# Will this change to a Trainium2 kernel pass its check?

The kernel runs 3 model parts in a row (whispe, codegen350, persimmon) on the 8 cores of one Trainium2 chip. It is written with Tile and Bass and kept as a source tree under src/, which a build step joins into one file. The check builds it, runs it in the instruction-level simulator with the race detector on, and compares the outputs with a reference. The source before the change passes.

## The change

~~~diff
--- a/src/common/ownnorm.py
+++ b/src/common/ownnorm.py
@@ -13,12 +13,13 @@
     @property
     def r(self):
         return slice(*self.rows)
-def dve_stats(k, o):
+def dve_stats(k, o, halves=(0, 1)):
     st = k.t[o.scratch + "_st"]
-    k.dve.wait_ge(k.s["ln_x"], 2 * o.u + 1)
-    k.dve.bn_stats(st[o.r, 0:6], k.bank[o.x[0]][o.r, :])
-    k.dve.wait_ge(k.s["ln_x"], 2 * o.u + 2)
-    k.dve.bn_stats(st[o.r, 6:12], k.bank[o.x[1]][o.r, :]).then_inc(k.s["ln_st"], 1)
+    for i in halves:
+        k.dve.wait_ge(k.s["ln_x"], 2 * o.u + 1 + i)
+        stats = k.dve.bn_stats(st[o.r, 6 * i:6 * i + 6], k.bank[o.x[i]][o.r, :])
+        if i:
+            stats.then_inc(k.s["ln_st"], 1)
 def dve_moments(k, o):
     mv, ve = k.t[o.scratch + "_mv"], k.t[o.scratch + "_ve"]
     k.dve.wait_ge(k.s["ln_st"], o.u + 1)
--- a/src/common/softmax.py
+++ b/src/common/softmax.py
@@ -5,9 +5,10 @@
     return tuple(f"{c.p}_{x}" for x in COUNTS)
 def first_run(c, b):
     return sum(len(r) for r in c.runs[:b])
-def pe_scores(k, c, n):
+def pe_scores(k, c, n, part=slice(None)):
     m, count = c.tiles[n], len(c.pieces[n])
-    for r, (h, k0, k1) in enumerate(c.pieces[n]):
+    for r in range(count)[part]:
+        h, k0, k1 = c.pieces[n][r]
         i = count * n + r
         if i >= len(c.sbanks):
             k.pe.wait_ge(k.s[c.p + "_mx"], i - len(c.sbanks) + 1)
--- a/src/persimmon/up.py
+++ b/src/persimmon/up.py
@@ -2,17 +2,25 @@
 from src.common.types import ACT, ALU
 from src.persimmon.config import HIDDEN
 BANKS = (6, 7, 4, 5)
-SEMS = ("u3_gb", "u3_mm", "u3_rl", "u3_sq")
+ON_ACT = (1, 3, 5, 7)
+SEMS = ("u3_gb", "u3_ga", "u3_mm", "u3_rl", "u3_sq")
 REMOTE = ("r_e6a", "r_e6b")
-def dve_gain(k):
-    vf, g, b = k.t["vf"], COL["persimmon_g_m"], COL["persimmon_b_m"]
-    for c in range(8):
-        if c % 4 == 0:
-            k.dve.wait_ge(k.s["r_e6" + "ab"[c // 4]], 16)
-        src = k.t["nall3"][:, :, c, :].rearrange("p r (m i) -> p m r i", m=2)
-        for n in (c, 8 + c):
-            out = k.t["hT3"][:, n].rearrange("p (m r i) -> p m r i", m=2, r=8)
-            k.dve.tensor_scalar(out, src, vf[:, g + n:g + n + 1], vf[:, b + n:b + n + 1], ALU.mult, ALU.add).then_inc(k.s["u3_gb"], 1)
+def _ends(k, c, s):
+    vf, n = k.t["vf"], 8 * s + c
+    src = k.t["nall3"][:, :, c, :].rearrange("p r (m i) -> p m r i", m=2)
+    out = k.t["hT3"][:, n].rearrange("p (m r i) -> p m r i", m=2, r=8)
+    g, b = COL["persimmon_g_m"] + n, COL["persimmon_b_m"] + n
+    return out, src, vf[:, g:g + 1], vf[:, b:b + 1]
+def gain(k, c):
+    if c % 4 == 0:
+        k.dve.wait_ge(k.s["r_e6" + "ab"[c // 4]], 16)
+    for s in (0,) if c in ON_ACT else (0, 1):
+        out, src, g, b = _ends(k, c, s)
+        k.dve.tensor_scalar(out, src, g, b, ALU.mult, ALU.add).then_inc(k.s["u3_gb"], 1)
+def act_gain(k, c):
+    k.act.wait_ge(k.s["r_e6" + "ab"[c // 4]], 16)
+    out, src, g, b = _ends(k, c, 1)
+    k.act.activation(out, src, ACT.Identity, bias=b, scale=g).then_inc(k.s["u3_ga"], 1)
 def pe(k, tile):
     out = k.bank[BANKS[tile % 4]][:, 0:256]
     if tile == 0:
@@ -25,8 +33,10 @@
         k.pe.wait_ge(k.s["u3_sq"], tile - 3)
     for x in range(16):
         n = 8 * (x % 2) + x // 2
-        if tile == 0:
-            k.pe.wait_ge(k.s["u3_gb"], x + 1)
+        if tile == 0 and x % 2 and x // 2 in ON_ACT:
+            k.pe.wait_ge(k.s["u3_ga"], ON_ACT.index(x // 2) + 1)
+        elif tile == 0:
+            k.pe.wait_ge(k.s["u3_gb"], x + 1 - x // 4)
         mm = k.pe.matmul(out, k.t[f"wu3{n // 4}"][:, n % 4, tile::HIDDEN], k.t["hT3"][:, n], start=x == 0, stop=x == 15)
     mm.then_inc(k.s["u3_mm"], 1)
 def act_relu(k, tile):
--- a/src/schedule/first.py
+++ b/src/schedule/first.py
@@ -36,8 +36,8 @@
         n1.pool_rstd(k, m)
     consts.pool_shape(k)
     o1.pool_deal(k, 0)
+    own.pool_rstd(k, o1.NORM[0])
     o1.pool_deal(k, 1)
-    own.pool_rstd(k, o1.NORM[0])
     own.pool_gather_halves(k, o1.NORM[0], "e20", "hall10")
     consts.pool_columns(k)
     own.pool_rstd(k, o1.NORM[1])
@@ -73,10 +73,11 @@
     q1.dve_values(k, 1)
     a1.dve_blocks(k)
     u0, u1 = o1.NORM
+    own.dve_stats(k, u0, (0,))
     a1.dve_norm(k, 4)
+    own.dve_stats(k, u0, (1,))
+    own.dve_moments(k, u0)
     a1.dve_norm(k, 5)
-    own.dve_stats(k, u0)
-    own.dve_moments(k, u0)
     own.dve_scale(k, u0)
     own.dve_lift(k, u0)
     o1.dve_low(k, 0)
@@ -119,8 +120,8 @@
     a1.act_blocks(k)
     u0, u1 = o1.NORM
     a1.act_lift(k, 4)
+    own.act_keep(k, u0)
     a1.act_lift(k, 5)
-    own.act_keep(k, u0)
     own.act_scale(k, u0)
     own.act_lift(k, u0)
     for i in (0, 1):
@@ -167,15 +168,21 @@
     k.pe.wait_ge(k.s["q1_ev"], 8)
     k.pe.wait_ge(k.s["q1_pad"], 5)
     a1.pe_blocks(k)
-    a1.pe_logits(k)
-    o1.pe_open(k, 0)
+    k.pe.wait_ge(k.s["a1_mx"], 24)
+    for a in range(6):
+        a1.pe_logits(k, a)
+        if a in (1, 3):
+            o1.pe_open(k, 0, a // 2)
+        else:
+            warm.pe(k, 1, 2)
+    o1.pe_half(k, 0, 0)
     a1.pe_mix(k, 4)
+    o1.pe_half(k, 0, 1)
     a1.pe_turn(k, 4)
-    o1.pe_half(k, 0, 0)
     a1.pe_mix(k, 5)
+    for i in (0, 1):
+        o1.pe_open(k, 1, i)
     a1.pe_turn(k, 5)
-    o1.pe_half(k, 0, 1)
-    o1.pe_open(k, 1)
     o1.pe_half(k, 1, 0)
     own.pe_turn(k, o1.NORM[0])
     o1.pe_half(k, 1, 1)
@@ -235,14 +242,17 @@
     a2.pe_first_scores(k)
     k.pe.wait_ge(k.s["da"], 6)
     k.pe.wait_ge(k.s["db"], 6)
-    mlp.pe_up(k, m2.FFN, 2)
+    mlp.pe_up(k, m2.FFN, 2, 0)
     a2.pe_rows(k, 0)
-    for a in range(4):
-        a2.pe_logits(k, 0, a)
-        if a in (1, 3):
-            a2.pe_scores(k, 2 + a // 2)
+    a2.pe_scores(k, 2)
+    mlp.pe_up(k, m2.FFN, 2, 1)
+    a2.pe_logits(k, 0, 0)
+    a2.pe_scores(k, 3)
+    a2.pe_logits(k, 0, 1)
+    mlp.pe_up(k, m2.FFN, 3, 0)
+    a2.pe_logits(k, 0, 2)
+    a2.pe_logits(k, 0, 3)
     a2.pe_rows(k, 1)
-    mlp.pe_up(k, m2.FFN, 3, 0)
     a2.pe_mix(k, 0)
     for a in (0, 1):
         a2.pe_logits(k, 1, a)
@@ -252,9 +262,10 @@
     a2.pe_turn(k, 1)
     for n in (2, 3):
         a2.pe_mix(k, n)
+        warm.pe(k, 1, 2)
         a2.pe_turn(k, n)
     k.pe.wait_ge(k.s["w7"], 16)
-    k.pe.wait_ge(k.s["a2_lf"], 4)
+    k.pe.wait_ge(k.s["a2_lf"], 2)
     for q in (6, 7):
         m2.pe_down(k, q)
 def emit(k, loads):
--- a/src/schedule/second.py
+++ b/src/schedule/second.py
@@ -6,49 +6,52 @@
 from src.schedule.common import end
 from src.whispe import finish as f1
 def pool(k):
-    for q in (8, 9):
-        mlp.pool_part(k, q, f"e5{m2.PIECES[q][0]}", f"land2{m2.PIECES[q][0]}")
+    mlp.pool_part(k, 8, "e50", "land20")
     own.pool_rstd(k, f2.HAND3)
+    mlp.pool_part(k, 9, "e51", "land21")
     own.pool_gather_halves(k, f2.HAND3, "e6", "nall3")
     k.pool.wait_ge(k.s["r_e6b"], 16)
     f1.pool_collect(k, 1)
     for j in (1, 0):
         f2.pool_collect(k, j)
 def dve(k):
-    for q in (8, 9):
-        mlp.dve_part(k, q, m2.PIECES[q][1][1])
+    mlp.dve_part(k, 8, m2.PIECES[8][1][1])
     own.dve_stats(k, f2.HAND3)
     own.dve_moments(k, f2.HAND3)
     own.dve_scale(k, f2.HAND3)
+    mlp.dve_part(k, 9, m2.PIECES[9][1][1])
     own.dve_lift(k, f2.HAND3)
     f1.dve_rows(k)
     f2.dve_rows(k)
-    u3.dve_gain(k)
+    for c in range(8):
+        u3.gain(k, c)
     for tile in range(8):
         u3.dve_square(k, tile)
 def act(k):
-    for q in (8, 9):
-        mlp.act_part(k, q, m2.PIECES[q][1][0])
+    mlp.act_part(k, 8, m2.PIECES[8][1][0])
     own.act_keep(k, f2.HAND3)
     own.act_scale(k, f2.HAND3)
+    mlp.act_part(k, 9, m2.PIECES[9][1][0])
     own.act_lift(k, f2.HAND3)
     f1.act_rows(k)
     f2.act_rows(k)
+    for c in u3.ON_ACT:
+        u3.act_gain(k, c)
     for tile in range(8):
         u3.act_relu(k, tile)
 def pe(k):
-    for q in (8, 9):
-        m2.pe_down(k, q)
+    m2.pe_down(k, 8)
     f2.pe_residual(k, 1)
     f2.pe_sum(k, 1)
+    m2.pe_down(k, 9)
+    own.pe_turn(k, f2.HAND3)
     k.pe.wait_ge(k.s["da"], 10)
     k.pe.wait_ge(k.s["db"], 10)
     f1.pe_residual(k, 1)
     f1.pe_sum(k, 1)
-    own.pe_turn(k, f2.HAND3)
     f2.pe_residual(k, 0)
     f2.pe_sum(k, 0)
-    warm.pe(k, 8, 1)
+    warm.pe(k, 4, 1)
     for tile in range(8):
         u3.pe(k, tile)
 def emit(k, loads):
--- a/src/whispe/attention.py
+++ b/src/whispe/attention.py
@@ -10,12 +10,15 @@
     for b in (0, 1):
         sm.pe_scores(k, C, 2 * b + 2)
         sm.pe_rows(k, C, b)
+        if b == 0:
+            warm.pe(k, 1, 5)
+        sm.pe_scores(k, C, 2 * b + 3, slice(0, 2))
         for a in range(6):
             sm.pe_logits(k, C, b, a)
-            if b and a == 1:
-                sm.pe_mix(k, C, 0)
-            if a == 2:
-                sm.pe_scores(k, C, 2 * b + 3)
+            if a == 1:
+                sm.pe_scores(k, C, 2 * b + 3, slice(2, 4))
+                if b:
+                    sm.pe_mix(k, C, 0)
             if b and a == 3:
                 sm.pe_turn(k, C, 0)
                 sm.pe_mix(k, C, 1)
@@ -25,11 +28,8 @@
         if n == 2:
             sm.pe_rows(k, C, 2)
         sm.pe_turn(k, C, n)
-def pe_logits(k):
-    k.pe.wait_ge(k.s["a1_mx"], 24)
-    for a in range(6):
-        sm.pe_logits(k, C, 2, a)
-        warm.pe(k, 1, 2)
+def pe_logits(k, a):
+    sm.pe_logits(k, C, 2, a)
 def pe_mix(k, n):
     sm.pe_mix(k, C, n)
 def pe_turn(k, n):
--- a/src/whispe/outproj.py
+++ b/src/whispe/outproj.py
@@ -13,17 +13,15 @@
 def pool_deal(k, g):
     k.pool.wait_ge(k.s["a1_lf"], 6 if g else 4)
     deal(k, f"e1{g}", k.t[f"mixR1{g}"][:], k.t[f"mixT1{g}"][:])
-def pe_open(k, g):
-    r = slice(*ROWS[g])
-    if g == 0:
+def pe_open(k, g, i):
+    r, out, cols = slice(*ROWS[g]), k.bank[4 * g + i], slice(512 * i, 512 * i + 512)
+    if g == 0 and i == 0:
         k.pe.wait_ge(k.s["xo"], 48)
         k.pe.wait_ge(k.s["c_ld1"], 16 * 6)
-    else:
+    if g == 1 and i == 0:
         k.pe.wait_ge(k.s["a1_ex"], 18)
-    for i in (0, 1):
-        out, cols = k.bank[4 * g + i][r, :], slice(512 * i, 512 * i + 512)
-        k.pe.matmul(out, k.t["ones"][0:1, 0:OWN[g]], k.t["bo"][:, cols], start=True, stop=False)
-        k.pe.matmul(out, k.t["ident"][0:r.stop, r], k.t["xo"][0:r.stop, cols], start=False, stop=False)
+    k.pe.matmul(out[r, :], k.t["ones"][0:1, 0:OWN[g]], k.t["bo"][:, cols], start=True, stop=False)
+    k.pe.matmul(out[r, :], k.t["ident"][0:r.stop, r], k.t["xo"][0:r.stop, cols], start=False, stop=False)
 def pe_half(k, g, i):
     r, cols = slice(*ROWS[g]), slice(512 * i, 512 * i + 512)
     if g == 0 and i == 0:
@@ -34,10 +32,6 @@
     for c in range(8):
         mm = k.pe.matmul(k.bank[4 * g + i][r, :], k.t[f"mixR1{g}"][:, c], k.t[f"wo1{c // 4}"][:, c % 4, cols], start=False, stop=c == 7)
     mm.then_inc(k.s["ln_x"], 1)
-def pe(k, g):
-    pe_open(k, g)
-    pe_half(k, g, 0)
-    pe_half(k, g, 1)
 def dve_low(k, g):
     r = slice(*ROWS[g])
     k.dve.wait_ge(k.s["ln_nc"], g + 1)
~~~

## Review

The change reorders PE, vector, activation and pool work, mainly in src/schedule/first.py and src/schedule/second.py, and splits the out-projection opening, the statistics and the gain. The first question is which files src/ holds, so that each semaphore and bank can be followed to its definition.

~~~text
$ wc -l src/*
     1 src/NAME
   112 src/bringup/base.py
    98 src/bringup/l1.py
   115 src/bringup/l2.py
    63 src/bringup/l3.py
   206 src/build.py
    32 src/codegen350/attention.py
    32 src/codegen350/config.py
    34 src/codegen350/finish.py
    13 src/codegen350/mlp.py
    29 src/codegen350/plan.py
    53 src/codegen350/qkv.py
    27 src/codegen350/tables.py
    40 src/common/arena.py
    65 src/common/consts.py
     9 src/common/ctx.py
    12 src/common/exchange.py
    68 src/common/mlp.py
    76 src/common/ownnorm.py
    38 src/common/plan.py
     9 src/common/sems.py
   109 src/common/softmax.py
    25 src/common/stream.py
     7 src/common/types.py
     4 src/common/warm.py
    53 src/main.py
    13 src/persimmon/config.py
    22 src/persimmon/down.py
    30 src/persimmon/finish.py
    14 src/persimmon/plan.py
    42 src/persimmon/up.py
    24 src/schedule/common.py
    39 src/schedule/ends.py
   266 src/schedule/first.py
    60 src/schedule/second.py
    31 src/schedule/third.py
    61 src/whispe/attention.py
    36 src/whispe/config.py
    42 src/whispe/finish.py
    28 src/whispe/fold.py
     9 src/whispe/mlp.py
    63 src/whispe/norm_in.py
    46 src/whispe/outproj.py
    49 src/whispe/plan.py
    45 src/whispe/qkv.py
  2250 total
~~~

The listing gave src/schedule/first.py as 266 lines. This read of its middle part asks in which order vector, activation and tensor engine code stands between lines 81 and 160 before the change.

~~~text
$ cat -n src/schedule/first.py | sed -n '81,160p'
81	    own.dve_lift(k, u0)
82	    o1.dve_low(k, 0)
83	    own.dve_stats(k, u1)
84	    own.dve_moments(k, u1)
85	    mlp.dve_gain(k, m1.FFN[0])
86	    own.dve_scale(k, u1)
87	    own.dve_lift(k, u1)
88	    o1.dve_low(k, 1)
89	    for q in range(4):
90	        mlp.dve_part(k, q, m1.BANKS[q][1])
91	        if q == 1:
92	            mlp.dve_gain(k, m1.FFN[1])
93	    q2.dve_pads(k)
94	    own.dve_stats(k, HAND2)
95	    own.dve_moments(k, HAND2)
96	    own.dve_scale(k, HAND2)
97	    own.dve_lift(k, HAND2)
98	    mlp.dve_part(k, 4, m1.BANKS[4][1])
99	    mlp.dve_gain(k, m2.FFN)
100	    mlp.dve_part(k, 5, m1.BANKS[5][1])
101	    for n in (0, 1):
102	        q2.dve_products(k, n)
103	    q2.dve_values(k)
104	    a2.dve(k)
105	    for q in (6, 7):
106	        mlp.dve_part(k, q, m2.PIECES[q][1][1])
107	def act(k):
108	    consts.act_early(k)
109	    n1.act_scale(k, 1)
110	    n1.lift(k, 0)
111	    n1.act_scale(k, 2)
112	    n1.act_scale(k, 3)
113	    n1.lift(k, 2)
114	    fold.act(k)
115	    n1.act_scale(k, 4)
116	    n1.lift(k, 4)
117	    q1.act_evacuate(k, 0)
118	    q1.act_evacuate(k, 1)
119	    a1.act_blocks(k)
120	    u0, u1 = o1.NORM
121	    a1.act_lift(k, 4)
122	    a1.act_lift(k, 5)
123	    own.act_keep(k, u0)
124	    own.act_scale(k, u0)
125	    own.act_lift(k, u0)
126	    for i in (0, 1):
127	        tb.act_turned(k, i)
128	    own.act_keep(k, u1)
129	    tb.act_tables(k)
130	    own.act_scale(k, u1)
131	    own.act_lift(k, u1)
132	    for tile in range(4):
133	        mlp.act_gelu(k, m1.FFN[0], tile)
134	    for q in range(4):
135	        mlp.act_part(k, q, m1.BANKS[q][0])
136	    for tile in (0, 1):
137	        mlp.act_gelu(k, m1.FFN[1], tile)
138	    own.act_keep(k, HAND2)
139	    own.act_scale(k, HAND2)
140	    own.act_lift(k, HAND2)
141	    for tile in (2, 3):
142	        mlp.act_gelu(k, m1.FFN[1], tile)
143	    for q in (4, 5):
144	        mlp.act_part(k, q, m1.BANKS[q][0])
145	    q2.act_values(k)
146	    for n in (0, 1):
147	        q2.act_turned(k, n)
148	    sm.act_preload(k)
149	    a2.act(k)
150	    for tile in range(4):
151	        mlp.act_gelu(k, m2.FFN, tile)
152	    for q in (6, 7):
153	        mlp.act_part(k, q, m2.PIECES[q][1][0])
154	def pe(k):
155	    k.pe.wait_ge(k.s["c_pool"], 12)
156	    n1.pe_turn(k, 0)
157	    consts.pe_columns(k)
158	    for m in (1, 2, 3):
159	        n1.pe_turn(k, m)
160	    fold.pe(k)
~~~

This read of src/common/softmax.py asks which waits guard scores, rows and logits.

~~~text
$ cat -n src/common/softmax.py | sed -n '1,80p'
1	from src.common.types import ACT, ALU, AX, BF
2	COUNTS = ("sc", "mx", "nm", "rw", "re", "lg", "ex", "av", "rc", "mn", "tr", "lf")
3	SCALE = 0.125
4	def sems(c):
5	    return tuple(f"{c.p}_{x}" for x in COUNTS)
6	def first_run(c, b):
7	    return sum(len(r) for r in c.runs[:b])
8	def pe_scores(k, c, n):
9	    m, count = c.tiles[n], len(c.pieces[n])
10	    for r, (h, k0, k1) in enumerate(c.pieces[n]):
11	        i = count * n + r
12	        if i >= len(c.sbanks):
13	            k.pe.wait_ge(k.s[c.p + "_mx"], i - len(c.sbanks) + 1)
14	        rows, bank = slice(64 * h, 64 * h + 64), k.bank[c.sbanks[i % len(c.sbanks)]]
15	        q, keys = k.t[f"q{c.layer}{h}"], k.t[f"k{c.layer}{h}"]
16	        mm = k.pe.matmul(bank[:, 0:k1 - k0], q[rows, 128 * m:128 * m + 128], keys[rows, k0:k1], start=True, stop=not c.causal)
17	        if c.causal:
18	            mm = k.pe.matmul(bank[:, k1 - k0 - 128:k1 - k0], k.t["ident"][:], k.t["mask"][:], start=False, stop=True)
19	        mm.then_inc(k.s[c.p + "_sc"], 1)
20	def dve_max(k, c, n):
21	    count, nm = len(c.pieces[n]), k.t[c.p + "_nm"]
22	    for r, (h, k0, k1) in enumerate(c.pieces[n]):
23	        i = count * n + r
24	        k.dve.wait_ge(k.s[c.p + "_sc"], i + 1)
25	        src = k.bank[c.sbanks[i % len(c.sbanks)]][:, 0:k1 - k0]
26	        if c.parts == 1:
27	            k.dve.tensor_reduce(nm[:, n, h:h + 1], src, AX.X, ALU.max, negate=True).then_inc(k.s[c.p + "_mx"], 1)
28	        else:
29	            mx = k.t[c.p + "_mx"]
30	            k.dve.tensor_reduce(mx[:, n, h, r // 2:r // 2 + 1], src, AX.X, ALU.max).then_inc(k.s[c.p + "_mx"], 1)
31	    if c.parts == 2:
32	        k.dve.wait_ge(k.s[c.p + "_mx"], count * (n + 1))
33	        k.dve.tensor_reduce(nm[:, n], k.t[c.p + "_mx"][:, n], AX.X, ALU.max, negate=True).then_inc(k.s[c.p + "_nm"], 1)
34	def pe_rows(k, c, b):
35	    r0 = first_run(c, b)
36	    bank, nm = k.bank[c.lbanks[r0 % 2]], k.t[c.p + "_nm"]
37	    if c.parts == 1:
38	        k.pe.wait_ge(k.s[c.p + "_mx"], len(c.pieces[0]) * (2 * b + 2))
39	    else:
40	        k.pe.wait_ge(k.s[c.p + "_nm"], 2 * b + 2)
41	    if r0 >= 2:
42	        k.pe.wait_ge(k.s[c.p + "_ex"], r0 - 1)
43	    for u in (0, 1):
44	        for h in (0, 1):
45	            pad = 64 - 64 * h
46	            mm = k.pe.matmul(bank[pad:pad + 1, 128 * u:128 * u + 128], nm[:, 2 * b + u, h:h + 1], k.t["ident"][:], start=True, stop=True)
47	    mm.then_inc(k.s[c.p + "_rw"], 1)
48	def act_rows(k, c, b):
49	    bank, j = k.bank[c.lbanks[first_run(c, b) % 2]], c.blocks[b]
50	    k.act.wait_ge(k.s[c.p + "_rw"], b + 1)
51	    for h in (0, 1):
52	        pad = slice(64 - 64 * h, 65 - 64 * h)
53	        k.act.copy(k.t[f"q{c.layer}{h}"][pad, 256 * j:256 * j + 256], bank[pad, 0:256]).then_inc(k.s[c.p + "_re"], 1)
54	def pe_logits(k, c, b, a):
55	    r, j = first_run(c, b) + a, c.blocks[b]
56	    h, tiles = c.runs[b][a]
57	    bank, q, keys = k.bank[c.lbanks[r % 2]], k.t[f"q{c.layer}{h}"], k.t[f"k{c.layer}{h}"]
58	    if a == 0:
59	        k.pe.wait_ge(k.s[c.p + "_re"], 2 * b + 2)
60	    elif r >= 2:
61	        k.pe.wait_ge(k.s[c.p + "_ex"], r - 1)
62	    at = 0
63	    for kt, _, q0, w, masked in tiles:
64	        q1 = 256 * j + q0
65	        mm = k.pe.matmul(bank[:, at:at + w], keys[:, 128 * kt:128 * kt + 128], q[:, q1:q1 + w], start=True, stop=not masked)
66	        if masked:
67	            mm = k.pe.matmul(bank[:, at:at + 128], k.t["ident"][:], k.t["maskT"][:], start=False, stop=True)
68	        at += w
69	    mm.then_inc(k.s[c.p + "_lg"], 1)
70	def act_exp(k, c, b, a):
71	    r = first_run(c, b) + a
72	    h, tiles = c.runs[b][a]
73	    width, col = sum(t[3] for t in tiles), tiles[0][1]
74	    if b >= 2 and a == 0:
75	        k.act.wait_ge(k.s[c.p + "_av"], 2 * b - 2)
76	    k.act.wait_ge(k.s[c.p + "_lg"], r + 1)
77	    k.act.activation(k.t[f"pT{c.layer}{b % 2}"][:, h, col:col + width], k.bank[c.lbanks[r % 2]][:, 0:width], ACT.Exp, scale=SCALE).then_inc(k.s[c.p + "_ex"], 1)
78	def pe_mix(k, c, n):
79	    b = n // 2
80	    pT, v, bank = k.t[f"pT{c.layer}{b % 2}"], k.t[f"v{c.layer}"], k.bank[c.mbank]
~~~

Lines 11 to 14 showed score slots guarded by the _mx count and lines 58 to 61 logits banks guarded by _re and _ex. This read of the rest asks how pe_mix, pe_turn, norm and lift are guarded.

~~~text
$ cat -n src/common/softmax.py | sed -n '78,109p'
78	def pe_mix(k, c, n):
79	    b = n // 2
80	    pT, v, bank = k.t[f"pT{c.layer}{b % 2}"], k.t[f"v{c.layer}"], k.bank[c.mbank]
81	    k.pe.wait_ge(k.s[c.p + "_ex"], first_run(c, b + 1))
82	    if n:
83	        k.pe.wait_ge(k.s[c.p + "_mn"], n)
84	    for h in (0, 1):
85	        for kt in c.keys[n]:
86	            p = c.column(n, kt)
87	            mm = k.pe.matmul(bank[:, 128 * h:128 * h + 65], pT[:, h, p:p + 128], v[:, kt, h, 0:65], start=kt == 0, stop=kt == c.keys[n][-1])
88	    mm.then_inc(k.s[c.p + "_av"], 1)
89	def dve_norm(k, c, n):
90	    bank, rc = k.bank[c.mbank][:, 0:256].rearrange("p (h e) -> p h e", h=2), k.t[c.p + "_rc"]
91	    k.dve.wait_ge(k.s[c.p + "_av"], n + 1)
92	    k.dve.reciprocal(rc[:, n], bank[:, :, 64]).then_inc(k.s[c.p + "_rc"], 1)
93	    if n >= 2:
94	        k.dve.wait_ge(k.s[c.p + "_tr"], n - 1)
95	    k.dve.wait_ge(k.s[c.p + "_rc"], n + 1)
96	    out = k.t[f"mix{c.layer}"][:, n % 2].rearrange("p (h e) -> p h e", h=2)
97	    k.dve.tensor_tensor(out, bank[:, :, 0:64], rc[:, n].unsqueeze(2).broadcast_to([128, 2, 64]), ALU.mult).then_inc(k.s[c.p + "_mn"], 1)
98	def pe_turn(k, c, n):
99	    k.pe.wait_ge(k.s[c.p + "_mn"], n + 1)
100	    if n:
101	        k.pe.wait_ge(k.s[c.p + "_lf"], n)
102	    k.pe.transpose(k.bank[c.tbank][:].bitcast(BF)[:, 0:128], k.t[f"mix{c.layer}"][:, n % 2], k.t["ident"][:]).then_inc(k.s[c.p + "_tr"], 1)
103	def lift(k, c, n):
104	    engine, copy = (k.dve, k.dve.tensor_copy) if c.lift_on_dve else (k.act, k.act.copy)
105	    engine.wait_ge(k.s[c.p + "_tr"], n + 1)
106	    out, pattern, sizes = c.lifted(k, n)
107	    copy(out, k.bank[c.tbank][:].bitcast(BF)[:, 0:128].rearrange(pattern, **sizes)).then_inc(k.s[c.p + "_lf"], 1)
108	def act_preload(k):
109	    k.act.activation(k.t["act0"][0:1, 0:1], k.t["half"][0:1, 0:1], ACT.Exp)
~~~

Lines 80 to 102 showed that pe_mix waits _ex and _mn and pe_turn waits _mn and _lf. This read of src/whispe/config.py asks which banks the layer's scores, logits, mix and transposes take, against banks 4*g+i of pe_open.

~~~text
$ cat -n src/whispe/config.py | sed -n '1,36p'
1	T, BLOCKS = 768, 3
2	TILES = 6
3	GROUPS = ((0, 4), (4, 6))
4	ON_DVE = (0, 5)
5	LIFT_DVE = (1, 3, 5)
6	OWN = (64, 32)
7	ROWS = ((0, 64), (64, 96))
8	_ALL = slice(None)
9	_QKV = tuple(("wqkv1", (_ALL, i), f"whispe_w_{n}", "(p k) n -> p k n", dict(p=128), (), (128, 3, 8, 128)) for i, n in enumerate("qkv"))
10	_WO = tuple((f"wo1{h}", _ALL, "whispe_w_o", "(r p) n -> p r n", dict(p=128), (_ALL, slice(4 * h, 4 * h + 4)), (128, 4, 1024)) for h in (0, 1))
11	LOADS = (
12	    (_QKV, "start", "qkv1"),
13	    (_WO[:1], "start", "out1"),
14	    (_WO[1:], "start", "out1"),
15	    ((("wu1", _ALL, "whispe_w_up", "(p k) n -> p k n", dict(p=128), (), (128, 8, 512)),), "start", "hand2"),
16	    ((("wd1", _ALL, "whispe_w_down", "(p f) n -> p f n", dict(p=128), (), (128, 4, 1024)),), "start", "hand2"),
17	)
18	class Attn:
19	    p, layer, causal = "a1", "1", False
20	    tiles = (0, 1, 2, 3, 4, 5)
21	    blocks = (0, 1, 2)
22	    parts = 2
23	    lift_on_dve = False
24	    sbanks, lbanks, mbank, tbank = (0, 1, 2, 3), (4, 5), 6, 7
25	    pieces = (((0, 0, 512), (1, 0, 512), (0, 512, 768), (1, 512, 768)),) * 6
26	    runs = tuple((h, tuple((kt, 256 * kt, 0, 256, False) for kt in (2 * a, 2 * a + 1))) for h in (0, 1) for a in (0, 1, 2))
27	    runs = (runs,) * 3
28	    keys = ((0, 1, 2, 3, 4, 5),) * 6
29	    @staticmethod
30	    def column(n, kt):
31	        return 256 * kt + 128 * (n % 2)
32	    @staticmethod
33	    def lifted(k, n):
34	        j, u = n // 2, n % 2
35	        g, at = (0, 32 * j) if j < 2 else (1, 0)
36	        return k.t[f"mixT1{g}"][:, 4 * u:4 * u + 4, at:at + 32], "p (c i) -> p c i", dict(c=4)
~~~

Line 24 showed score banks 0 to 3, logits banks 4 and 5, mix bank 6 and transpose bank 7, so pe_open(k, 0) takes score banks. This read of src/whispe/attention.py asks what order and which warm-up bank the blocks use before the change.

~~~text
$ cat -n src/whispe/attention.py | sed -n '1,61p'
1	from src.common import softmax as sm
2	from src.common import warm
3	from src.whispe.config import Attn as C
4	SEMS = sm.sems(C)
5	def pe_blocks(k):
6	    sm.pe_scores(k, C, 0)
7	    warm.pe(k, 3, 5)
8	    sm.pe_scores(k, C, 1)
9	    warm.pe(k, 3, 5)
10	    for b in (0, 1):
11	        sm.pe_scores(k, C, 2 * b + 2)
12	        sm.pe_rows(k, C, b)
13	        for a in range(6):
14	            sm.pe_logits(k, C, b, a)
15	            if b and a == 1:
16	                sm.pe_mix(k, C, 0)
17	            if a == 2:
18	                sm.pe_scores(k, C, 2 * b + 3)
19	            if b and a == 3:
20	                sm.pe_turn(k, C, 0)
21	                sm.pe_mix(k, C, 1)
22	    sm.pe_turn(k, C, 1)
23	    for n in (2, 3):
24	        sm.pe_mix(k, C, n)
25	        if n == 2:
26	            sm.pe_rows(k, C, 2)
27	        sm.pe_turn(k, C, n)
28	def pe_logits(k):
29	    k.pe.wait_ge(k.s["a1_mx"], 24)
30	    for a in range(6):
31	        sm.pe_logits(k, C, 2, a)
32	        warm.pe(k, 1, 2)
33	def pe_mix(k, n):
34	    sm.pe_mix(k, C, n)
35	def pe_turn(k, n):
36	    sm.pe_turn(k, C, n)
37	def dve_blocks(k):
38	    for n in (0, 1, 2, 3):
39	        sm.dve_max(k, C, n)
40	    for n in (0, 1):
41	        sm.dve_max(k, C, n + 4)
42	        sm.dve_norm(k, C, n)
43	    for n in (2, 3):
44	        sm.dve_norm(k, C, n)
45	def dve_norm(k, n):
46	    sm.dve_norm(k, C, n)
47	def act_blocks(k):
48	    for b in (0, 1):
49	        sm.act_rows(k, C, b)
50	        for a in range(6):
51	            sm.act_exp(k, C, b, a)
52	            if b and a == 3:
53	                sm.lift(k, C, 0)
54	    sm.lift(k, C, 1)
55	    sm.lift(k, C, 2)
56	    sm.act_rows(k, C, 2)
57	    sm.lift(k, C, 3)
58	    for a in range(6):
59	        sm.act_exp(k, C, 2, a)
60	def act_lift(k, n):
61	    sm.lift(k, C, n)
~~~

Lines 40 to 42 showed the vector order max 4, norm 0, max 5, and lines 7, 9 and 32 the warm-ups, on bank 5 in the first two and on bank 2 in the last. This read of src/common/ownnorm.py asks which waits and tiles the moved statistics, rstd, keep, turn and lift carry.

~~~text
$ cat -n src/common/ownnorm.py | sed -n '1,76p'
1	from typing import NamedTuple
2	from src.common.exchange import gather
3	from src.common.types import ACT, ALU, BF, EPS
4	SEMS = ("ln_x", "ln_st", "ln_ag", "ln_ve", "ln_pw", "ln_hi", "ln_nb", "ln_na", "ln_nc", "ln_tp", "ln_ea", "ln_eb", "ln_lo")
5	class Own(NamedTuple):
6	    u: int
7	    rows: tuple
8	    x: tuple
9	    turned: tuple
10	    keep: str
11	    own: str
12	    scratch: str
13	    @property
14	    def r(self):
15	        return slice(*self.rows)
16	def dve_stats(k, o):
17	    st = k.t[o.scratch + "_st"]
18	    k.dve.wait_ge(k.s["ln_x"], 2 * o.u + 1)
19	    k.dve.bn_stats(st[o.r, 0:6], k.bank[o.x[0]][o.r, :])
20	    k.dve.wait_ge(k.s["ln_x"], 2 * o.u + 2)
21	    k.dve.bn_stats(st[o.r, 6:12], k.bank[o.x[1]][o.r, :]).then_inc(k.s["ln_st"], 1)
22	def dve_moments(k, o):
23	    mv, ve = k.t[o.scratch + "_mv"], k.t[o.scratch + "_ve"]
24	    k.dve.wait_ge(k.s["ln_st"], o.u + 1)
25	    k.dve.bn_aggr(mv[o.r], k.t[o.scratch + "_st"][o.r]).then_inc(k.s["ln_ag"], 1)
26	    k.dve.wait_ge(k.s["ln_ag"], o.u + 1)
27	    k.dve.tensor_scalar_add(ve[o.r, 0:1], mv[o.r, 1:2], EPS).then_inc(k.s["ln_ve"], 1)
28	def pool_rstd(k, o):
29	    k.pool.wait_ge(k.s["ln_ve"], o.u + 1)
30	    rs, ve = k.t[o.scratch + "_rs"], k.t[o.scratch + "_ve"]
31	    k.pool.tensor_tensor(rs[o.r, 0:1], ve[o.r, 0:1], k.t["half"][o.r, 0:1], ALU.pow).then_inc(k.s["ln_pw"], 1)
32	def act_keep(k, o):
33	    k.act.wait_ge(k.s["ln_st"], o.u + 1)
34	    for i in (0, 1):
35	        k.act.copy(k.t[o.keep][o.r, 512 * i:512 * i + 512], k.bank[o.x[i]][o.r, :]).then_inc(k.s["ln_hi"], 1)
36	def dve_scale(k, o):
37	    mv, rs, nb = (k.t[o.scratch + x] for x in ("_mv", "_rs", "_nb"))
38	    k.dve.wait_ge(k.s["ln_pw"], o.u + 1)
39	    k.dve.tensor_scalar(nb[o.r, 0:1], mv[o.r, 0:1], rs[o.r, 0:1], -1.0, ALU.mult, ALU.mult).then_inc(k.s["ln_nb"], 1)
40	    k.dve.wait_ge(k.s["ln_hi"], 2 * o.u + 1)
41	    k.dve.tensor_scalar(k.t[o.scratch + "_n"][o.r, 0:512], k.bank[o.x[0]][o.r, :], mv[o.r, 0:1], rs[o.r, 0:1], ALU.subtract, ALU.mult).then_inc(k.s["ln_na"], 1)
42	def act_scale(k, o):
43	    if o.u:
44	        k.act.wait_ge(k.s["ln_tp"], 2 * o.u)
45	    k.act.wait_ge(k.s["ln_nb"], o.u + 1)
46	    rs, nb = k.t[o.scratch + "_rs"], k.t[o.scratch + "_nb"]
47	    k.act.activation(k.t[o.scratch + "_n"][o.r, 512:1024], k.bank[o.x[1]][o.r, :], ACT.Identity, bias=nb[o.r, 0:1], scale=rs[o.r, 0:1]).then_inc(k.s["ln_nc"], 1)
48	def pe_turn(k, o):
49	    k.pe.wait_ge(k.s["ln_na"], o.u + 1)
50	    k.pe.wait_ge(k.s["ln_nc"], o.u + 1)
51	    n, ng = k.t[o.scratch + "_n"], o.rows[1] - o.rows[0]
52	    for c in range(8):
53	        out = k.bank[o.turned[c // 4]][:].bitcast(BF)[:, ng * (c % 4):ng * (c % 4) + ng]
54	        tp = k.pe.transpose(out, n[o.r, c::8], k.t["ident"][o.r, o.r])
55	        if c % 4 == 3:
56	            tp.then_inc(k.s["ln_tp"], 1)
57	def act_lift(k, o):
58	    ng = o.rows[1] - o.rows[0]
59	    k.act.wait_ge(k.s["ln_tp"], 2 * o.u + 1)
60	    src = k.bank[o.turned[0]][:].bitcast(BF)[:, 0:4 * ng].rearrange("p (c t) -> p c t", c=4)
61	    k.act.copy(k.t[o.own][:, 0:4], src).then_inc(k.s["ln_ea"], 1)
62	def dve_lift(k, o):
63	    ng = o.rows[1] - o.rows[0]
64	    k.dve.wait_ge(k.s["ln_tp"], 2 * o.u + 2)
65	    src = k.bank[o.turned[1]][:].bitcast(BF)[:, 0:4 * ng].rearrange("p (c t) -> p c t", c=4)
66	    k.dve.tensor_copy(k.t[o.own][:, 4:8], src).then_inc(k.s["ln_eb"], 1)
67	def pool_gather(k, o, name, hall):
68	    k.pool.wait_ge(k.s["ln_ea"], o.u + 1)
69	    k.pool.wait_ge(k.s["ln_eb"], o.u + 1)
70	    gather(k, name, k.t[hall][:].rearrange("p r c t -> p r (c t)"), k.t[o.own][:].rearrange("p c t -> p (c t)"))
71	def pool_gather_halves(k, o, name, hall):
72	    n = 4 * (o.rows[1] - o.rows[0])
73	    dst, src = k.t[hall][:].rearrange("p r c t -> p r (c t)"), k.t[o.own][:].rearrange("p c t -> p (c t)")
74	    for half, lifted in enumerate(("ln_ea", "ln_eb")):
75	        k.pool.wait_ge(k.s[lifted], o.u + 1)
76	        gather(k, name + "ab"[half], dst[:, :, n * half:n * half + n], src[:, n * half:n * half + n])
~~~

Lines 16 to 47 showed _st and _mv guarded by ln_st and ln_ag, pool_rstd by ln_ve and act_keep by ln_st. This read of src/whispe/outproj.py asks what pe_half and pe_open wait for and which banks and scratch NORM names.

~~~text
$ cat -n src/whispe/outproj.py | sed -n '1,46p'
1	from concourse import bass
2	from src.common.exchange import deal
3	from src.common.ownnorm import Own
4	from src.common.types import ALU
5	from src.whispe.config import OWN, ROWS
6	SEMS = ("xo",)
7	REMOTE = ("r_e10", "r_e11")
8	NORM = tuple(Own(g, ROWS[g], (4 * g, 4 * g + 1), (4 * g + 2, 4 * g + 3), "x1h", f"own1{g}", "ln") for g in (0, 1))
9	def sp_own_rows(k):
10	    pid = k.sp.partition_id()
11	    for j in range(3):
12	        k.sp.dma_start(k.t["xo"][32 * j:32 * j + 32], k.ins["whispe_x"][bass.ds(pid * 32 + 256 * j, 32), :]).then_inc(k.s["xo"], 16)
13	def pool_deal(k, g):
14	    k.pool.wait_ge(k.s["a1_lf"], 6 if g else 4)
15	    deal(k, f"e1{g}", k.t[f"mixR1{g}"][:], k.t[f"mixT1{g}"][:])
16	def pe_open(k, g):
17	    r = slice(*ROWS[g])
18	    if g == 0:
19	        k.pe.wait_ge(k.s["xo"], 48)
20	        k.pe.wait_ge(k.s["c_ld1"], 16 * 6)
21	    else:
22	        k.pe.wait_ge(k.s["a1_ex"], 18)
23	    for i in (0, 1):
24	        out, cols = k.bank[4 * g + i][r, :], slice(512 * i, 512 * i + 512)
25	        k.pe.matmul(out, k.t["ones"][0:1, 0:OWN[g]], k.t["bo"][:, cols], start=True, stop=False)
26	        k.pe.matmul(out, k.t["ident"][0:r.stop, r], k.t["xo"][0:r.stop, cols], start=False, stop=False)
27	def pe_half(k, g, i):
28	    r, cols = slice(*ROWS[g]), slice(512 * i, 512 * i + 512)
29	    if g == 0 and i == 0:
30	        k.pe.wait_ge(k.s["w1"], 16)
31	        k.pe.wait_ge(k.s["w2"], 16)
32	    if i == 0:
33	        k.pe.wait_ge(k.s[f"r_e1{g}"], 16)
34	    for c in range(8):
35	        mm = k.pe.matmul(k.bank[4 * g + i][r, :], k.t[f"mixR1{g}"][:, c], k.t[f"wo1{c // 4}"][:, c % 4, cols], start=False, stop=c == 7)
36	    mm.then_inc(k.s["ln_x"], 1)
37	def pe(k, g):
38	    pe_open(k, g)
39	    pe_half(k, g, 0)
40	    pe_half(k, g, 1)
41	def dve_low(k, g):
42	    r = slice(*ROWS[g])
43	    k.dve.wait_ge(k.s["ln_nc"], g + 1)
44	    for i in (0, 1):
45	        cols = slice(512 * i, 512 * i + 512)
46	        k.dve.tensor_tensor(k.t["x1l"][r, cols], k.bank[4 * g + i][r, :], k.t["x1h"][r, cols], ALU.subtract).then_inc(k.s["ln_lo"], 1)
~~~

Line 8 showed NORM[0] on banks 0, 1 with transposes in 2, 3 and NORM[1] on 4, 5 with transposes in 6, 7; pe_half 0 waits r_e10. Ahead of m2.pe_down 6 and 7 stands a2_lf 4, which the change lowers to 2. This read of src/codegen350/attention.py asks which engine lifts the second layer's tiles.

~~~text
$ cat -n src/codegen350/attention.py | sed -n '1,32p'
1	from src.common import softmax as sm
2	from src.codegen350.config import Attn as C
3	SEMS = sm.sems(C)
4	def pe_first_scores(k):
5	    k.pe.wait_ge(k.s["q2_pad"], 5)
6	    k.pe.wait_ge(k.s["q2_ev"], 4)
7	    k.pe.wait_ge(k.s["q2_vv"], 1)
8	    for n in (0, 1):
9	        sm.pe_scores(k, C, n)
10	def pe_rows(k, b):
11	    sm.pe_rows(k, C, b)
12	def pe_logits(k, b, a):
13	    sm.pe_logits(k, C, b, a)
14	def pe_scores(k, n):
15	    sm.pe_scores(k, C, n)
16	def pe_mix(k, n):
17	    if n == 0:
18	        k.pe.wait_ge(k.s["a2_mx"], 8)
19	    sm.pe_mix(k, C, n)
20	def pe_turn(k, n):
21	    sm.pe_turn(k, C, n)
22	def dve(k):
23	    for n in range(4):
24	        sm.dve_max(k, C, n)
25	    for n in range(4):
26	        sm.dve_norm(k, C, n)
27	        sm.lift(k, C, n)
28	def act(k):
29	    for b in (0, 1):
30	        sm.act_rows(k, C, b)
31	        for a in range(len(C.runs[b])):
32	            sm.act_exp(k, C, b, a)
~~~

The vector engine lifts n after norm n. This read of src/codegen350/config.py asks which banks the second layer's scores, logits, mix and transposes take.

~~~text
$ cat -n src/codegen350/config.py | sed -n '1,32p'
1	T, OWN = 512, 64
2	_ALL = slice(None)
3	_QKVO = tuple((f"w{n}2", _ALL, f"codegen350_w_{n}", "(p k) n -> p k n", dict(p=128), (), (128, 8, 128)) for n in "qkv")
4	_QKVO += (("wo2", _ALL, "codegen350_w_o", "p n -> p n", {}, (), (128, 1024)),)
5	LOADS = (
6	    (_QKVO, "start", "mlp2"),
7	    ((("wu2", _ALL, "codegen350_w_up", "(p k) n -> p k n", dict(p=128), (), (128, 8, 512)),), "start", "mlp2"),
8	    ((("wd2", _ALL, "codegen350_w_down", "(p f) n -> p f n", dict(p=128), (), (128, 4, 1024)),), "start", "mlp2"),
9	)
10	class Attn:
11	    p, layer, causal = "a2", "2", True
12	    tiles, blocks, parts = (2, 3, 0, 1), (1, 0), 1
13	    lift_on_dve = True
14	    sbanks, lbanks, mbank, tbank = (0, 1), (2, 3), 0, 1
15	    pieces = tuple(((0, 0, 128 * m + 128), (1, 0, 128 * m + 128)) for m in tiles)
16	    runs = (
17	        tuple((h, run) for h in (0, 1) for run in (
18	            ((0, 0, 0, 256, False), (1, 256, 0, 256, False)),
19	            ((2, 512, 0, 256, True), (3, 768, 128, 128, True)),
20	        )),
21	        tuple((h, ((0, 0, 0, 256, True), (1, 256, 128, 128, True))) for h in (0, 1)),
22	    )
23	    keys = ((0, 1, 2), (0, 1, 2, 3), (0,), (0, 1))
24	    @staticmethod
25	    def column(n, kt):
26	        last = 3 if n < 2 else 1
27	        return 256 * kt + (0 if kt == last else 128 * (n % 2))
28	    @staticmethod
29	    def lifted(k, n):
30	        j, c0 = Attn.tiles[n] // 2, 4 * (Attn.tiles[n] % 2)
31	        out = k.t["mixT2"][:, 2 * j:2 * j + 2, 16 * c0:16 * c0 + 64].rearrange("p u (c i) -> p c u i", c=4)
32	        return out, "p (c u i) -> p c u i", dict(c=4, u=2)
~~~

Line 14 showed score banks 0 and 1, logits 2 and 3, mix 0, transposes 1. This read of src/codegen350/mlp.py asks which banks the up and down pieces 6 to 9 take.

~~~text
$ cat -n src/codegen350/mlp.py | sed -n '1,13p'
1	from src.common import mlp
2	from src.common.mlp import Ffn
3	from src.common.plan import COL
4	REMOTE = tuple(f"r_e5{m}" for m in range(4))
5	FFN = Ffn(2, 64, "hall2", ("e4a", "e4b"), COL["codegen350_g_a"], COL["codegen350_b_a"], "wu2", COL["codegen350_b_up"],
6	          ((4, 0), (5, 0), (6, 0), (7, 0)), "hid2", "wd2")
7	PIECES = {6: (2, (4, 5)), 7: (3, (6, 7)), 8: (0, (4, 5)), 9: (1, (6, 7))}
8	def pe_down(k, q):
9	    m, banks = PIECES[q]
10	    if q >= 8:
11	        k.pe.wait_ge(k.s["da"], q - 1)
12	        k.pe.wait_ge(k.s["db"], q - 1)
13	    mlp.pe_down(k, FFN, m, banks, extra=(k.t["mixT2"][:, m], k.t["wo2"]), first=q == 6)
~~~

Line 7 gave pieces 6 and 8 banks 4, 5 and 7 and 9 banks 6, 7, reading mixT2 at m 2, 3, 0, 1. This read of src/common/mlp.py asks what pe_up, pe_down, the parts and pool_part wait for.

~~~text
$ cat -n src/common/mlp.py | sed -n '1,68p'
1	from typing import NamedTuple
2	from src.common.exchange import deal_rows
3	from src.common.types import ACT, ALU
4	SEMS = ("mg", "up", "ge", "dn", "da", "db")
5	class Ffn(NamedTuple):
6	    u: int
7	    tokens: int
8	    hall: str
9	    arrival: tuple
10	    gain: int
11	    bias: int
12	    wu: str
13	    b_up: int
14	    ubanks: tuple
15	    hid: str
16	    wd: str
17	def dve_gain(k, f):
18	    hall, vf = k.t[f.hall], k.t["vf"]
19	    k.dve.wait_ge(k.s["c_vec"], 3)
20	    for c in range(8):
21	        if c % 4 == 0:
22	            k.dve.wait_ge(k.s["r_" + f.arrival[c // 4]], 16)
23	        part = hall[:, :, c, :]
24	        g, b = vf[:, f.gain + c:f.gain + c + 1], vf[:, f.bias + c:f.bias + c + 1]
25	        k.dve.tensor_scalar(part, part, g, b, ALU.mult, ALU.add).then_inc(k.s["mg"], 1)
26	def pe_up(k, f, tile, half=None):
27	    bank, col = f.ubanks[tile]
28	    out = k.bank[bank][:, col:col + 8 * f.tokens].rearrange("p (r t) -> p r t", r=8)
29	    for c in range(8) if half is None else range(4 * half, 4 * half + 4):
30	        if tile == 0:
31	            k.pe.wait_ge(k.s["mg"], 8 * f.u + c + 1)
32	        mm = k.pe.matmul(out, k.t[f.wu][:, c, tile::4], k.t[f.hall][:, :, c, :], start=c == 0, stop=c == 7)
33	    if half != 0:
34	        mm.then_inc(k.s["up"], 1)
35	def act_gelu(k, f, tile):
36	    bank, col = f.ubanks[tile]
37	    k.act.wait_ge(k.s["c_vec"], 3)
38	    last = max(i for i in range(4) if f.ubanks[i][0] == bank)
39	    k.act.wait_ge(k.s["up"], 4 * f.u + last + 1)
40	    n = f.tokens // 16
41	    src = k.bank[bank][:, col:col + 8 * f.tokens].rearrange("p (r m i) -> p r m i", r=8, m=n)
42	    dst = k.t[f.hid][:, tile].rearrange("p m (r i) -> p r m i", r=8)
43	    k.act.activation(dst, src, ACT.Gelu_apprx_tanh, bias=k.t["vf"][:, f.b_up + tile:f.b_up + tile + 1]).then_inc(k.s["ge"], 1)
44	def pe_down(k, f, m, banks, extra=None, first=False):
45	    hid, wd = k.t[f.hid], k.t[f.wd]
46	    for half in (0, 1):
47	        cols, out = slice(512 * half, 512 * half + 512), k.bank[banks[half]][:]
48	        for i in range(4):
49	            if first and half == 0:
50	                k.pe.wait_ge(k.s["ge"], 4 * f.u + i + 1)
51	            mm = k.pe.matmul(out, hid[:, i, m], wd[:, i, cols], start=i == 0, stop=i == 3 and extra is None)
52	        if extra is not None:
53	            mm = k.pe.matmul(out, extra[0], extra[1][:, cols], start=False, stop=True)
54	        mm.then_inc(k.s["dn"], 1)
55	def act_part(k, q, bank):
56	    k.act.wait_ge(k.s["dn"], 2 * q + 1)
57	    if 4 <= q < 8:
58	        k.act.wait_ge(k.s[f"p{q % 4}"], 16)
59	    k.act.copy(k.t[f"part{q % 4}"][:, 0:512], k.bank[bank][:]).then_inc(k.s["da"], 1)
60	def dve_part(k, q, bank):
61	    k.dve.wait_ge(k.s["dn"], 2 * q + 2)
62	    if 4 <= q < 8:
63	        k.dve.wait_ge(k.s[f"p{q % 4}"], 16)
64	    k.dve.tensor_copy(k.t[f"part{q % 4}"][:, 512:1024], k.bank[bank][:]).then_inc(k.s["db"], 1)
65	def pool_part(k, q, name, land):
66	    k.pool.wait_ge(k.s["da"], q + 1)
67	    k.pool.wait_ge(k.s["db"], q + 1)
68	    deal_rows(k, name, k.t[land][:], k.t[f"part{q % 4}"][:], f"p{q % 4}")
~~~

Lines 55 to 68 showed parts 8 and 9 copied without a p wait and pool_part waiting for da and db. With a2_lf at 2, down 8 still waits for da 7 and db 7, and db 7 is raised by the vector engine after the lifts.

## Verdict

1. The change moves statistics, rstd, openings, halves and some second-section work earlier, splits gain between vector and activation, and lowers a2_lf from 4 to 2.
2. First layer: halves 0 and 1 on the tensor engine precede turn 4 and mix 5, so ln_x 1 and 2 come before anything needing norm 5; norm 4 needs av 5 from mix 4. This order is acyclic. Openings use banks 0, 1 after a1_mx 24; 4, 5 follow a1_ex 18.
3. Score parts: slots 12 to 15 need mx 9 to 12, slots 20 to 23 need mx 17 to 20, and maxima 2 and 4 need only scores already issued.
4. a2_lf 2: pieces 6, 7 read mixT2 2, 3, filled by lifts 0, 1. Piece 8 rests on db 7, which follows every lift on vector; in-order completion is likely, as bn_stats line 19 already relies on it.
5. Warm-ups: in the second layer, bank 2 follows a2_ex 6.
6. Gain: x+1-x//4 gives 1, 3, 4, 6, 7 at x=0, 2, 4, 6, 8, matching vector order; u3_ga has one writer.
7. Weighing most: step 4.

Forecast: passes.

## The check

~~~text
tile_stack_whispe_codegen350_persimmon.py: 39 modules, 1716 lines
Relative error of output 0 in the simulator: 3.503e-03
Relative error of output 1 in the simulator: 4.930e-03
Relative error of output 2 in the simulator: 5.715e-03
1 passed
~~~

## What the pass rests on

The check answered that the changed kernel passes, with relative errors 3.503e-03, 4.930e-03 and 5.715e-03 on outputs 0, 1 and 2. The one semaphore that the change adds is u3_ga in src/persimmon/up.py; does the race detector stop the kernel when that wait alone is gone?

The wait on u3_ga in pe of src/persimmon/up.py guards hT3 tiles 9, 11, 13 and 15, which the activation engine now writes in act_gain and the tensor engine reads in tile 0. The u3_gb waits count vector gains and say nothing of the activation engine, and act_relu waits for u3_mm in the opposite direction. Without the u3_ga wait, the matmuls at x = 3, 7, 11 and 15 should read hT3 with no order after its writer, so the race detector should report a data race.

~~~diff
--- a/src/persimmon/up.py
+++ b/src/persimmon/up.py
@@ -34,7 +34,7 @@
     for x in range(16):
         n = 8 * (x % 2) + x // 2
         if tile == 0 and x % 2 and x // 2 in ON_ACT:
-            k.pe.wait_ge(k.s["u3_ga"], ON_ACT.index(x // 2) + 1)
+            pass
         elif tile == 0:
             k.pe.wait_ge(k.s["u3_gb"], x + 1 - x // 4)
         mm = k.pe.matmul(out, k.t[f"wu3{n // 4}"][:, n % 4, tile::HIDDEN], k.t["hT3"][:, n], start=x == 0, stop=x == 15)
~~~

Data race: a RaceCondition on hT3 between an activation-engine write in act_gain and a tensor-engine read in the tile 0 matmuls of src/persimmon/up.py, likely first at x = 3.

~~~text
tile_stack_whispe_codegen350_persimmon.py: 39 modules, 1716 lines
E   concourse.bass_interp.WorkerRaceCondition: Worker process crashed during simulation: 1 (exit code 1), 2 (exit code 1), 3 (exit code 1), 5 (exit code 1), 6 (exit code 1), 7 (exit code 1), 8 (exit code 1)
E   Worker 1 raised bass_rust.RaceCondition: Single-core race (core 0)
E   READ(timed_kernel/hT3_230) without proper synchronization with prior op WRITE(timed_kernel/hT3_230) which is Activation instruction #114, but this READ is only synchronized with Activation instructions through #112.
E   Prior Instruction I-1926 : ACT Activation wait:S[r_e6a]>=16 out=[dt.bfloat16@timed_kernel/hT3_230_set+2304:[[4096, 128], [1, 256]]] in=[dt.bfloat16@timed_kernel/nall3_229_set+32:[[2048, 128], [16, 2], [256, 8], [1, 16]], dt.float32@timed_kernel/vf_106_set+83:[[104, 128], [1, 1]], dt.float32@timed_kernel/vf_106_set+67:[[104, 128], [1, 1]], 0] func=ActivationFunctionType.Identity  update:S[u3_ga]++1 layer=timed_kernel
E   Current Instruction I-2087 :  PE Matmult out=[dt.float32@bank6_set:[[512, 128], [1, 256]]] in=[dt.bfloat16@timed_kernel/hT3_230_set+2304:[[4096, 128], [1, 256]], dt.bfloat16@timed_kernel/wu32_137_set+1024:[[4096, 128], [8, 128]]] start_tensor_calc=False stop_tensor_calc=False tile_size=(128, 128) tile_position=(0, 0)  layer=timed_kernel
E   Prior WRITE AP: PhysicalAccessPattern(ap=[[4096, 128], [1, 256]], offset=2304, dtype=dt.bfloat16, dynamic_ap_info=None, memref='timed_kernel/hT3_230', memsetref='timed_kernel/hT3_230_set', shape_register=None, bass_ap=None)
E   Current READ AP: PhysicalAccessPattern(ap=[[4096, 128], [1, 256]], offset=2304, dtype=dt.bfloat16, dynamic_ap_info=None, memref='timed_kernel/hT3_230', memsetref='timed_kernel/hT3_230_set', shape_register=None, bass_ap=None)
E   Shadow view of prior WRITE:1184
E   Shadow view of current READ:1184
E   Prior Instruction Traceback:
E     File "test_sim_stack_whispe_codegen350_persimmon.py", line 1161, in test_tile_stack_whispe_codegen350_persimmon
E       _rtest()
E     File "test_sim_stack_whispe_codegen350_persimmon.py", line 867, in test_tile_stack_whispe_codegen350_persimmon
E       _ret = tile_stack_whispe_codegen350_persimmon_kernel(tc, ins, outs)
E     File "src/main.py:43, in tile_stack_whispe_codegen350_persimmon_kernel
E       schedule_second__emit(k, loads)
E     File "src/schedule/second.py:60, in schedule_second__emit
E       schedule_second__act(k)
E     File "src/schedule/second.py:39, in schedule_second__act
E       persimmon_up__act_gain(k, c)
E     File "src/persimmon/up.py:23, in persimmon_up__act_gain
E       k.act.activation(out, src, common_types__ACT.Identity, bias=b, scale=g).then_inc(k.s["u3_ga"], 1)
E   Current Instruction Traceback:
E     File "test_sim_stack_whispe_codegen350_persimmon.py", line 1161, in test_tile_stack_whispe_codegen350_persimmon
E       _rtest()
E     File "test_sim_stack_whispe_codegen350_persimmon.py", line 867, in test_tile_stack_whispe_codegen350_persimmon
E       _ret = tile_stack_whispe_codegen350_persimmon_kernel(tc, ins, outs)
E     File "src/main.py:43, in tile_stack_whispe_codegen350_persimmon_kernel
E       schedule_second__emit(k, loads)
E     File "src/schedule/second.py:62, in schedule_second__emit
E       schedule_second__pe(k)
E     File "src/schedule/second.py:56, in schedule_second__pe
E       persimmon_up__pe(k, tile)
E     File "src/persimmon/up.py:40, in persimmon_up__pe
E       mm = k.pe.matmul(out, k.t[f"wu3{n // 4}"][:, n % 4, tile::persimmon_config__HIDDEN], k.t["hT3"][:, n], start=x == 0, stop=x == 15)
E   caused by RuntimeError: in instruction I-2087: OpDebugInfo(OpDebugInfoData { op_name: None, tensorizer_id: None, filename: Some("tile_stack_whispe_codegen350_persimmon.py"), lineno: Some(824), bass_funcname: Some("persimmon_up__pe"), kernel_name: Some("test_tile_stack_whispe_codegen350_persimmon:timed_kernel"), 
E   (The other workers' errors are in this exception's `raised`, and on stderr.)
1 failed
~~~

## Why

In src/persimmon/up.py the change splits the writing of hT3: the activation engine, in act_gain, writes slices 9, 11, 13 and 15 and raises u3_ga; the vector engine writes the others and raises u3_gb. In tile 0 the matmuls at x = 3, 7, 11 and 15 wait for u3_ga, the others for u3_gb. The changed kernel passed. With the u3_ga wait alone replaced by pass, worker 1 raised RaceCondition: a matmul read hT3 slice 9 unsynchronized with the activation write. The runs do not isolate the other moves, including a2_lf lowered from 4 to 2.

In the source before and in the version that passed, each tile 0 matmul followed a wait on a count raised by the engine writing its hT3 slice; without that wait for the activation slices, the run failed.

Read before the verdict: src/schedule/first.py:81-160, src/common/softmax.py:1-80, src/common/softmax.py:78-109, src/whispe/config.py:1-36, src/whispe/attention.py:1-61, src/common/ownnorm.py:1-76, src/whispe/outproj.py:1-46, src/codegen350/attention.py:1-32, src/codegen350/config.py:1-32, src/codegen350/mlp.py:1-13, src/common/mlp.py:1-68.
